# Will this change to a Trainium2 kernel pass its check?

The kernel runs 3 model parts in a row (pe, gru, lumina) on the 8 cores of one Trainium2 chip. It is written with Tile and Bass and kept as a source tree under src/, which a build step joins into one file. The check builds it, runs it in the instruction-level simulator with the race detector on, and compares the outputs with a reference. The source before the change passes.

## The change

~~~diff
--- a/src/lumina/bound.py
+++ b/src/lumina/bound.py
@@ -15,11 +15,11 @@
         s.ls.up(v.tensor_tensor(out=t["lgs"][:, 2:3], in0=t["lgs"][:, 0:1], in1=t["lgs"][:, 1:2], op=ALU.add))
 def spread(nc, a, t, s):
     s.ls.wait(nc.tensor, 1)
-    s.lp.up(nc.tensor.matmul(a.bank(3, 1, at=120), lhsT=t["ones"][0:1, :], rhs=t["lgs"][:, 2:3], start=True, stop=True))
+    s.lp.up(nc.tensor.matmul(a.bank(0, 1, at=120), lhsT=t["ones"][0:1, :], rhs=t["lgs"][:, 2:3], start=True, stop=True))
 def store(nc, a, t, s):
     v, sb = nc.vector, t["lsb"]
     s.lp.wait(v, 1)
-    s.lb.wait(v, s.lb.up(v.tensor_copy(sb[:, 2:3], a.bank(3, 1, at=120))))
+    s.lb.wait(v, s.lb.up(v.tensor_copy(sb[:, 2:3], a.bank(0, 1, at=120))))
     s.lb.wait(v, s.lb.up(v.tensor_scalar(sb[:, 3:4], sb[:, 2:3], LIMIT, None, ALU.is_le)))
     s.lb.up(v.tensor_scalar(sb[:, 0:1], sb[:, 3:4], c.SCALE, None, ALU.mult))
     s.lb.up(v.scalar_tensor_tensor(sb[:, 1:2], sb[:, 2:3], -PER_SQUARE, sb[:, 3:4], ALU.mult, ALU.mult))
--- a/src/lumina/fold.py
+++ b/src/lumina/fold.py
@@ -5,23 +5,23 @@
 def head_vectors(nc, a, t, k, s, stream, tk):
     for ticket in tk["lg"]:
         stream.need(nc.tensor, ticket)
-    s.gt.up(nc.tensor.transpose(a.bank_bf(3, 4, at=160)[:, 0:3], t["lgrow"][:, :], k.ident[0:3, 0:3]))
+    s.gt.up(nc.tensor.transpose(a.bank_bf(0, 4, at=160)[:, 0:3], t["lgrow"][:, :], k.ident[0:3, 0:3]))
 def biases(nc, a, t, s, stream, tk):
     s.mc.wait(nc.tensor, 1)
     for ticket in tk["lqkv"]:
         stream.need(nc.tensor, ticket)
     for col, at, m, p in BIASES:
         for ch in range(c.K):
-            last = nc.tensor.matmul(a.bank(3, 1, rows=slice(p, p + m), at=100 + col), lhsT=t["lwraw"][:, ch, at : at + m], rhs=t["modb"][:, ch : ch + 1], start=ch == 0, stop=ch == c.K - 1, skip_group_check=True)
+            last = nc.tensor.matmul(a.bank(0, 1, rows=slice(p, p + m), at=100 + col), lhsT=t["lwraw"][:, ch, at : at + m], rhs=t["modb"][:, ch : ch + 1], start=ch == 0, stop=ch == c.K - 1, skip_group_check=True)
     for ch in range(c.K):
-        last = nc.tensor.matmul(a.bank(3, 192, rows=slice(0, 1), at=256), lhsT=t["modb"][:, ch : ch + 1], rhs=t["lwraw"][:, ch, 384:576], start=ch == 0, stop=ch == c.K - 1, skip_group_check=True)
+        last = nc.tensor.matmul(a.bank(0, 192, rows=slice(0, 1), at=256), lhsT=t["modb"][:, ch : ch + 1], rhs=t["lwraw"][:, ch, 384:576], start=ch == 0, stop=ch == c.K - 1, skip_group_check=True)
     s.bt.up(last)
 def store(nc, a, t, s):
     s.bt.wait(nc.vector, 1)
     s.gt.wait(nc.vector, 1)
-    nc.vector.tensor_copy(t["lgv"][:, 0:3], a.bank_bf(3, 4, at=160)[:, 0:3])
-    nc.vector.tensor_copy(t["lbias"][:, 0:3], a.bank(3, 3, at=100))
-    s.bs.up(nc.vector.tensor_copy(t["lbv"][:, :], a.bank(3, 192, rows=slice(0, 1), at=256)))
+    nc.vector.tensor_copy(t["lgv"][:, 0:3], a.bank_bf(0, 4, at=160)[:, 0:3])
+    nc.vector.tensor_copy(t["lbias"][:, 0:3], a.bank(0, 3, at=100))
+    s.bs.up(nc.vector.tensor_copy(t["lbv"][:, :], a.bank(0, 192, rows=slice(0, 1), at=256)))
 def projections(nc, t, s, stream, tk):
     v = nc.vector
     for ticket in tk["lqkv"]:
--- a/src/lumina/mod.py
+++ b/src/lumina/mod.py
@@ -35,10 +35,10 @@
     return every[:, :, :]
 def columns(nc, a, t, k, s, stream, ticket):
     stream.need(nc.tensor, ticket)
-    s.mt.up(nc.tensor.transpose(a.bank(3, 72), t["modrow"][:, :], k.ident32[0:72, 0:72]))
+    s.mt.up(nc.tensor.transpose(a.bank(0, 72), t["modrow"][:, :], k.ident32[0:72, 0:72]))
 def store_columns(nc, a, t, s):
     s.mt.wait(nc.vector, 1)
-    ps = a.bank(3, 72)
+    ps = a.bank(0, 72)
     nc.vector.tensor_copy(t["modT"][:, :], ps)
     nc.vector.tensor_copy(t["modb"][:, :], ps)
     s.mc.up(nc.vector.tensor_scalar(t["scaleT"][:, :], ps, 1.0, None, ALU.add))
--- a/src/pe/mlp_section.py
+++ b/src/pe/mlp_section.py
@@ -21,17 +21,16 @@
         tk |= l_load.mlp_down(nc, t, ins, stream)
         for m in range(mlp.M):
             mlp.up(nc, a, t, s, stream, tk, m)
-            if m == 20:
+            if m == 24:
                 tables.transpose(nc, a, t, k, s)
-                fold.head_vectors(nc, a, t, k, s, stream, tk)
-                bound.spread(nc, a, t, s)
-                mod.columns(nc, a, t, k, s, stream, row)
-            if m == 24:
-                fold.biases(nc, a, t, s, stream, tk)
-        for sem in (s.lc, s.mc, s.bs, s.lf2):
-            sem.wait(nc.tensor, 1)
-        for n in range(2):
-            mlp.down_g(nc, a, t, s, stream, tk, n)
+        s.ge.wait(nc.tensor, mlp.M - 3)
+        fold.head_vectors(nc, a, t, k, s, stream, tk)
+        bound.spread(nc, a, t, s)
+        mod.columns(nc, a, t, k, s, stream, row)
+        s.lc.wait(nc.tensor, 1)
+        mlp.down_g(nc, a, t, s, stream, tk, 0)
+        fold.biases(nc, a, t, s, stream, tk)
+        mlp.down_g(nc, a, t, s, stream, tk, 1)
         for m in range(mlp.M):
             mlp.gelu(nc, a, t, s, m)
             if m == 14:
@@ -40,11 +39,11 @@
         bound.squares(nc, t, s, stream, tk)
         tables.store(nc, a, t, s)
         mod.store_columns(nc, a, t, s)
+        fold.projections(nc, t, s, stream, tk)
+        drive.selectors(nc, t, k, s)
+        mlp.finish(nc, a, t, s, "g", 0)
         fold.store(nc, a, t, s)
         bound.store(nc, a, t, s)
-        fold.projections(nc, t, s, stream, tk)
-        drive.selectors(nc, t, k, s)
-        for n in range(2):
-            mlp.finish(nc, a, t, s, "g", n)
-        close(nc, a, s, done, "dve act pe", [(s.ge, ["hid", 0, 2]), (s.y, ["y_g"])], [every])
+        mlp.finish(nc, a, t, s, "g", 1)
+        close(nc, a, s, done, "dve act pe", [(s.ge, ["hid", 2]), (s.y, ["y_g"])], [every])
 
~~~

## Review

The change moves PSUM work from bank 3 to bank 0 and reorders the PE and DVE streams in src/pe/mlp_section.py. What does the whole section look like before the change, and which helpers does it call?

~~~text
$ cat -n src/pe/mlp_section.py | sed -n '1,60p'
1	from src.common.sems import Sems, close
2	from src.gru import drive
3	from src.gru import load as gru_load
4	from src.lumina import bound, fold, mod, tables
5	from src.lumina import load as l_load
6	from src.pe import ln_m, mlp
7	def section(tc, a, t, k, ins, stream, tk, every):
8	    nc = tc.nc
9	    s = Sems(tc, "pm", own="ge y fin", pe="mt gt bt lt lp up dn", act="ld", dve="mc bs lf lw lc fy se xm lq ls lb lf2")
10	    done = {}
11	    a.used.clear()
12	    with tc.tile_critical(name="pe_mlp", done=done):
13	        tk |= gru_load.small(nc, t, ins, stream)
14	        row = stream.load(nc.sync, t["modrow"][:, :], every.rearrange("r o (c p) -> (r o c) p", p=128))
15	        s.up.wait(nc.sync, mlp.M // 2)
16	        tk |= gru_load.w_in(nc, t, ins, stream)
17	        s.up.wait(nc.sync, mlp.M)
18	        tk |= gru_load.weights(nc, t, ins, stream)
19	        s.lw.wait(nc.sync, 1)
20	        s.bt.wait(nc.sync, 1)
21	        tk |= l_load.mlp_down(nc, t, ins, stream)
22	        for m in range(mlp.M):
23	            mlp.up(nc, a, t, s, stream, tk, m)
24	            if m == 20:
25	                tables.transpose(nc, a, t, k, s)
26	                fold.head_vectors(nc, a, t, k, s, stream, tk)
27	                bound.spread(nc, a, t, s)
28	                mod.columns(nc, a, t, k, s, stream, row)
29	            if m == 24:
30	                fold.biases(nc, a, t, s, stream, tk)
31	        for sem in (s.lc, s.mc, s.bs, s.lf2):
32	            sem.wait(nc.tensor, 1)
33	        for n in range(2):
34	            mlp.down_g(nc, a, t, s, stream, tk, n)
35	        for m in range(mlp.M):
36	            mlp.gelu(nc, a, t, s, m)
37	            if m == 14:
38	                tables.duplicate(nc, t, s, stream, tk)
39	        ln_m.residual(nc, t, s)
40	        bound.squares(nc, t, s, stream, tk)
41	        tables.store(nc, a, t, s)
42	        mod.store_columns(nc, a, t, s)
43	        fold.store(nc, a, t, s)
44	        bound.store(nc, a, t, s)
45	        fold.projections(nc, t, s, stream, tk)
46	        drive.selectors(nc, t, k, s)
47	        for n in range(2):
48	            mlp.finish(nc, a, t, s, "g", n)
49	        close(nc, a, s, done, "dve act pe", [(s.ge, ["hid", 0, 2]), (s.y, ["y_g"])], [every])
~~~

The section shows up in a loop over mlp.M followed by down_g. What are UP_BANKS and M in src/pe/mlp.py, and which waits stand in up, gelu, down_g and finish?

~~~text
$ cat -n src/pe/mlp.py | sed -n '1,60p'
1	from concourse import mybir
2	from src.pe import config as c
3	from src.pe.proj import OWN, bc
4	AF = mybir.ActivationFunctionType
5	ALU = mybir.AluOpType
6	M = c.HIDDEN // 128
7	UP_BANKS = (0, 1, 4, 5)
8	LATE = 16
9	ORDER = tuple(range(LATE, M)) + tuple(range(LATE))
10	def up(nc, a, t, s, stream, tk, m):
11	    pe = nc.tensor
12	    half, at = m // 16, 128 * (m % 16)
13	    if m % 16 == 0:
14	        for ticket in tk["w_up", half]:
15	            stream.need(pe, ticket)
16	    s.ge.wait(pe, m - 3)
17	    ps = a.bank(UP_BANKS[m % 4], 160)
18	    for ch in range(c.K):
19	        last = pe.matmul(ps, lhsT=t[f"w_up{half}"][:, ch, at : at + 128], rhs=t["h2T"][:, ch, :], start=ch == 0, stop=ch == c.K - 1)
20	    s.up.up(last)
21	def gelu(nc, a, t, s, m):
22	    s.up.wait(nc.scalar, m + 1)
23	    s.ge.up(nc.scalar.activation(t["hid"][:, m, :], a.bank(UP_BANKS[m % 4], 160), AF.Gelu_apprx_tanh, bias=t["vec"][:, 16 + m : 17 + m]))
24	def down_g(nc, a, t, s, stream, tk, n):
25	    for i, m in enumerate(ORDER):
26	        s.ge.wait(nc.tensor, m + 1)
27	        stream.need(nc.tensor, tk["w_down"][m // 4])
28	        last = nc.tensor.matmul(a.bank(2 + n, rows=slice(0, 96)), lhsT=t["hid"][:, m, 0:96], rhs=t["w_down"][:, m, 512 * n : 512 * n + 512], start=i == 0, stop=i == M - 1)
29	    s.dn.up(last)
30	def down_e(nc, a, t, i):
31	    m = ORDER[i]
32	    for n in range(2):
33	        last = nc.tensor.matmul(a.bank(6, rows=slice(64 * n, 64 * n + 64)), lhsT=t["hid"][:, m, 96:160], rhs=t["w_down"][:, m, 512 * n : 512 * n + 512], start=i == 0, stop=i == M - 1)
34	    return last
35	def finish(nc, a, t, s, own, n=0):
36	    rows, cols = slice(0, OWN[own]), slice(512 * n, 512 * n + 512)
37	    if own == "g":
38	        s.dn.wait(nc.vector, n + 1)
39	        s.xm.wait(nc.vector, 2)
40	    tmp = t["bb_" + own][:, cols]
41	    s.fy.up(nc.vector.tensor_tensor(out=tmp, in0=a.bank(2 + n if own == "g" else 6, rows=rows), in1=bc(t, own, 2)[:, cols], op=ALU.mult))
42	    s.fy.wait(nc.vector, s.fy.count())
43	    s.y.up(nc.vector.tensor_tensor(out=t["y_" + own][:, cols], in0=t["xb_" + own][:, cols], in1=tmp, op=ALU.add))
~~~

src/pe/mlp.py shows that bank 0 takes up step m when m % 4 is 0, and that down_g waits on ge and on the w_down tickets; M is c.HIDDEN // 128. Where do w_down, lwraw and mlp_down occur in src/?

~~~text
$ grep -rnE 'w_down|lwraw|mlp_down|HIDDEN|lgrow' src
src/main.py:6:    return cols | vecs | {"gru_h0": (MESH, None), "lumina_w_down": (MESH, None)}
src/pe/config.py:1:ROWS, D, HEADS, HEAD, HIDDEN = 1280, 1024, 16, 64, 4096
src/pe/mlp.py:6:M = c.HIDDEN // 128
src/pe/mlp.py:27:        stream.need(nc.tensor, tk["w_down"][m // 4])
src/pe/mlp.py:28:        last = nc.tensor.matmul(a.bank(2 + n, rows=slice(0, 96)), lhsT=t["hid"][:, m, 0:96], rhs=t["w_down"][:, m, 512 * n : 512 * n + 512], start=i == 0, stop=i == M - 1)
src/pe/mlp.py:33:        last = nc.tensor.matmul(a.bank(6, rows=slice(64 * n, 64 * n + 64)), lhsT=t["hid"][:, m, 96:160], rhs=t["w_down"][:, m, 512 * n : 512 * n + 512], start=i == 0, stop=i == M - 1)
src/pe/front.py:96:        tk["w_down"] = load.down(nc, t, ins, stream, 1)
src/pe/plan.py:12:    "w_down": ("A", 0, (128, 32, 1024), BF),
src/pe/mlp_section.py:21:        tk |= l_load.mlp_down(nc, t, ins, stream)
src/pe/back.py:47:        tk["w_down"] = load.down(nc, t, ins, stream, 0) + tk["w_down"]
src/pe/load.py:45:    w = ins["pe_w_down"].rearrange("(c p) n -> p c n", p=128)
src/pe/load.py:46:    return [stream.load(nc.sync, t["w_down"][:, 4 * m : 4 * m + 4, :], w[:, 4 * m : 4 * m + 4, :]) for m in range(4 * part, 4 * part + 4)]
src/lumina/config.py:1:D, HEADS, HEAD, HIDDEN = 1536, 3, 64, 512
src/lumina/mlp.py:26:    for ticket in tk["lw_down"]:
src/lumina/mlp.py:30:        last = nc.tensor.matmul(a.bank(3 * u + n), lhsT=t["lhid"][:, m, 128 * u : 128 * u + 128], rhs=t["lw_down"][:, m, 512 * n : 512 * n + 512], start=m == 0, stop=m == 3)
src/lumina/plan.py:8:    "lwraw": ("C", 0, (128, 12, 576), BF),
src/lumina/plan.py:9:    "lgrow": ("C", 13824, (3, 128), BF),
src/lumina/plan.py:34:    "lw_down": ("C", 0, (128, 4, 1536), BF),
src/lumina/fold.py:8:    s.gt.up(nc.tensor.transpose(a.bank_bf(3, 4, at=160)[:, 0:3], t["lgrow"][:, :], k.ident[0:3, 0:3]))
src/lumina/fold.py:15:            last = nc.tensor.matmul(a.bank(3, 1, rows=slice(p, p + m), at=100 + col), lhsT=t["lwraw"][:, ch, at : at + m], rhs=t["modb"][:, ch : ch + 1], start=ch == 0, stop=ch == c.K - 1, skip_group_check=True)
src/lumina/fold.py:17:        last = nc.tensor.matmul(a.bank(3, 192, rows=slice(0, 1), at=256), lhsT=t["modb"][:, ch : ch + 1], rhs=t["lwraw"][:, ch, 384:576], start=ch == 0, stop=ch == c.K - 1, skip_group_check=True)
src/lumina/fold.py:31:        s.lf.up(v.tensor_scalar(t["lwqkv"][:, q, :], t["lwraw"][:, q, :], t["scaleT"][:, 12 + q : 13 + q], None, ALU.mult))
src/lumina/fold.py:35:        last = v.scalar_tensor_tensor(out, t["lwraw"][:, 6 + q, :], t["scaleT"][:, 18 + q : 19 + q], out, ALU.mult, ALU.add)
src/lumina/load.py:14:        k["lqkv"].append(stream.load(sp, t["lwraw"][:, :, 192 * m : 192 * m + 192], ins[name].rearrange("(c p) n -> p c n", p=128)))
src/lumina/load.py:15:    k["lg"] = [stream.load(sp, t["lgrow"][row : row + 1, 64 * j : 64 * j + 64], ins[f"lumina_g_{x}n"][:].partition_broadcast(1))
src/lumina/load.py:20:def mlp_down(nc, t, ins, stream):
src/lumina/load.py:21:    return {"lw_down": [stream.load(nc.sync, t["lw_down"][:, :, :], ins["lumina_w_down"].rearrange("(c p) n -> p c n", p=128))]}
~~~

src/pe/mlp.py gave the wait lines of up and down_g. The change also moves fold.biases, head_vectors and projections; which waits, increments and tiles does src/lumina/fold.py hold?

~~~text
$ cat -n src/lumina/fold.py | sed -n '1,60p'
1	from concourse import mybir
2	from src.lumina import config as c
3	ALU = mybir.AluOpType
4	BIASES = ((0, 0, 128, 0), (1, 192, 128, 0), (2, 128, 64, 0), (2, 320, 64, 64))
5	def head_vectors(nc, a, t, k, s, stream, tk):
6	    for ticket in tk["lg"]:
7	        stream.need(nc.tensor, ticket)
8	    s.gt.up(nc.tensor.transpose(a.bank_bf(3, 4, at=160)[:, 0:3], t["lgrow"][:, :], k.ident[0:3, 0:3]))
9	def biases(nc, a, t, s, stream, tk):
10	    s.mc.wait(nc.tensor, 1)
11	    for ticket in tk["lqkv"]:
12	        stream.need(nc.tensor, ticket)
13	    for col, at, m, p in BIASES:
14	        for ch in range(c.K):
15	            last = nc.tensor.matmul(a.bank(3, 1, rows=slice(p, p + m), at=100 + col), lhsT=t["lwraw"][:, ch, at : at + m], rhs=t["modb"][:, ch : ch + 1], start=ch == 0, stop=ch == c.K - 1, skip_group_check=True)
16	    for ch in range(c.K):
17	        last = nc.tensor.matmul(a.bank(3, 192, rows=slice(0, 1), at=256), lhsT=t["modb"][:, ch : ch + 1], rhs=t["lwraw"][:, ch, 384:576], start=ch == 0, stop=ch == c.K - 1, skip_group_check=True)
18	    s.bt.up(last)
19	def store(nc, a, t, s):
20	    s.bt.wait(nc.vector, 1)
21	    s.gt.wait(nc.vector, 1)
22	    nc.vector.tensor_copy(t["lgv"][:, 0:3], a.bank_bf(3, 4, at=160)[:, 0:3])
23	    nc.vector.tensor_copy(t["lbias"][:, 0:3], a.bank(3, 3, at=100))
24	    s.bs.up(nc.vector.tensor_copy(t["lbv"][:, :], a.bank(3, 192, rows=slice(0, 1), at=256)))
25	def projections(nc, t, s, stream, tk):
26	    v = nc.vector
27	    for ticket in tk["lqkv"]:
28	        stream.need(v, ticket)
29	    s.mc.wait(v, 1)
30	    for q in range(c.K1):
31	        s.lf.up(v.tensor_scalar(t["lwqkv"][:, q, :], t["lwraw"][:, q, :], t["scaleT"][:, 12 + q : 13 + q], None, ALU.mult))
32	    for q in range(c.K1):
33	        s.lf.wait(v, q + 1)
34	        out = t["lwqkv"][:, q, :]
35	        last = v.scalar_tensor_tensor(out, t["lwraw"][:, 6 + q, :], t["scaleT"][:, 18 + q : 19 + q], out, ALU.mult, ALU.add)
36	    s.lw.up(last)
~~~

lwraw lies in C at 0 for 13824 bytes (12 x 576 x 2) and lw_down in C at 0, so src/pe/mlp_section.py lines 19 and 20 guard that overwrite by lw and bt. The file src/common/sems.py is imported by line 1 of src/pe/mlp_section.py. What do Sems (with own) and close do with the list that lost its entry 0, and what does each wait compare?

~~~text
$ cat -n src/common/sems.py | sed -n '1,80p'
1	ENGINES = {"pe": "tensor", "act": "scalar", "dve": "vector", "pool": "gpsimd"}
2	class Sem:
3	    def __init__(self, tc, name):
4	        self.sem = tc.alloc_semaphore(name)
5	        self.n = self.base = 0
6	        self.seen = {}
7	    def rebase(self):
8	        self.base = self.n
9	        return self
10	    def count(self):
11	        return self.n - self.base
12	    def up(self, inst, by=1):
13	        inst.then_inc(self.sem, by)
14	        self.n += by
15	        return self.count()
16	    def wait(self, engine, value):
17	        key = str(engine.engine)
18	        value += self.base
19	        if value > self.base and value > self.seen.get(key, 0):
20	            engine.wait_ge(self.sem, value)
21	            self.seen[key] = value
22	class Sems:
23	    banks = {}
24	    def __init__(self, tc, section, own="", **by_engine):
25	        for name in own.split():
26	            setattr(self, name, Sem(tc, f"{section}_{name}"))
27	        for engine, names in by_engine.items():
28	            bank = self.banks.setdefault((id(tc), engine), [])
29	            for i, name in enumerate(names.split()):
30	                if i == len(bank):
31	                    bank.append(Sem(tc, f"{engine}_{i}"))
32	                assert not hasattr(self, name), name
33	                setattr(self, name, bank[i].rebase())
34	def close(nc, a, s, done, engines, early=(), dram=(), most=None, late=()):
35	    named = [n for _, names in early for n in names]
36	    for sem, names in early:
37	        done[(sem.sem, sem.n)] = a.whole(*names)
38	    if most:
39	        done[(most.sem, most.n)] = a.touched(*named, *late)
40	    for e in engines.split():
41	        s.fin.up(getattr(nc, ENGINES[e]).drain(fusable=True))
42	    done[(s.fin.sem, s.fin.n)] = (a.whole(*late) if most else a.touched(*named)) + list(dram)
~~~

Which banks do transpose and store of src/lumina/tables.py use, and which tiles does duplicate write, now that transpose follows up step 24?

~~~text
$ cat -n src/lumina/tables.py | sed -n '1,30p'
1	from src.common import rope
2	def duplicate(nc, t, s, stream, tk):
3	    for ticket in tk["lcs"]:
4	        stream.need(nc.scalar, ticket)
5	    for j in range(2):
6	        for h in range(2):
7	            last = rope.duplicate(nc, t["lcs"], t["lcsdup"], 2, j, h)
8	    s.ld.up(last)
9	def transpose(nc, a, t, k, s):
10	    s.ld.wait(nc.tensor, 1)
11	    for j in range(2):
12	        for n in range(2):
13	            last = rope.transpose(nc, t["lcsdup"], j, n, 2, n, k.ident, a.bank(2, 256, at=256 * j))
14	    s.lt.up(last)
15	def store(nc, a, t, s):
16	    s.lt.wait(nc.vector, 1)
17	    for j, out in enumerate(("cosL", "sinL")):
18	        dst = t[out][:, :].rearrange("p (s m i) -> p s m i", s=8, m=2)
19	        last = nc.vector.tensor_copy(dst, a.bank(2, 256, at=256 * j).rearrange("p (m s i) -> p s m i", m=2, s=8))
20	    s.lc.up(last)
~~~

The diff shows only part of src/lumina/bound.py. Who waits and increments ls, lq, lp, lb and lf2, and which of these did the deleted PE wait loop (lc, mc, bs, lf2) cover?

~~~text
$ cat -n src/lumina/bound.py | sed -n '1,40p'
1	from concourse import mybir
2	from src.lumina import config as c
3	ALU = mybir.AluOpType
4	AX = mybir.AxisListType
5	PER_SQUARE = c.SCALE * c.HEAD / 2 * (1 + 1 / 64)
6	LIMIT = 21.5 / PER_SQUARE
7	def squares(nc, t, s, stream, tk):
8	    v = nc.vector
9	    for ticket in tk["lg"]:
10	        stream.need(v, ticket)
11	    g = t["lgp"]
12	    s.lq.wait(v, s.lq.up(v.tensor_tensor(out=g[:, :], in0=g[:, :], in1=g[:, :], op=ALU.mult)))
13	    with nc.allow_low_precision("a bound, with a margin of 1/64"):
14	        s.lq.wait(v, s.lq.up(v.tensor_reduce(out=t["lgs"][:, 0:2], in_=g[:, :].rearrange("p (h d) -> p h d", h=2), axis=AX.X, op=ALU.max)))
15	        s.ls.up(v.tensor_tensor(out=t["lgs"][:, 2:3], in0=t["lgs"][:, 0:1], in1=t["lgs"][:, 1:2], op=ALU.add))
16	def spread(nc, a, t, s):
17	    s.ls.wait(nc.tensor, 1)
18	    s.lp.up(nc.tensor.matmul(a.bank(3, 1, at=120), lhsT=t["ones"][0:1, :], rhs=t["lgs"][:, 2:3], start=True, stop=True))
19	def store(nc, a, t, s):
20	    v, sb = nc.vector, t["lsb"]
21	    s.lp.wait(v, 1)
22	    s.lb.wait(v, s.lb.up(v.tensor_copy(sb[:, 2:3], a.bank(3, 1, at=120))))
23	    s.lb.wait(v, s.lb.up(v.tensor_scalar(sb[:, 3:4], sb[:, 2:3], LIMIT, None, ALU.is_le)))
24	    s.lb.up(v.tensor_scalar(sb[:, 0:1], sb[:, 3:4], c.SCALE, None, ALU.mult))
25	    s.lb.up(v.scalar_tensor_tensor(sb[:, 1:2], sb[:, 2:3], -PER_SQUARE, sb[:, 3:4], ALU.mult, ALU.mult))
26	    s.lf2.up(v.tensor_scalar(t["lflag"][:, :], sb[0:1, 2:3], LIMIT, None, ALU.is_gt))
~~~

The diff shows mod.columns moved to bank 0 without its surroundings. What do columns and store_columns wait on in src/lumina/mod.py?

~~~text
$ cat -n src/lumina/mod.py | sed -n '1,60p'
1	from concourse import mybir
2	from src.common import exchange
3	from src.common.arena import F32
4	from src.lumina import config as c
5	AF = mybir.ActivationFunctionType
6	ALU = mybir.AluOpType
7	def turn_cond(nc, a, t, k, s, stream, tk):
8	    stream.need(nc.tensor, tk["cond"])
9	    s.ct.up(nc.tensor.transpose(a.bank_bf(6, 12), t["lvrow"][:, :], k.ident[0:12, 0:12]))
10	def product(nc, a, t, s, stream, tk, chunks):
11	    s.cs.wait(nc.tensor, 1)
12	    for ch in chunks:
13	        stream.need(nc.tensor, tk["w_mod"][ch // 4])
14	        for n in range(3):
15	            last = nc.tensor.matmul(a.bank(7, c.W, rows=slice(32 * n, 32 * n + 1)), lhsT=t["condb"][:, ch : ch + 1], rhs=t["w_mod"][:, ch, c.W * n : c.W * n + c.W], start=ch == 0, stop=False)
16	    if ch == c.K - 1:
17	        s.md.up(last)
18	def silu(nc, a, t, s):
19	    s.ct.wait(nc.scalar, 1)
20	    s.cs.up(nc.scalar.activation(t["condb"][:, :], a.bank_bf(6, 12), AF.Silu))
21	def bias(nc, a, t, s, stream, tk):
22	    for n in range(3):
23	        row = slice(32 * n, 32 * n + 1)
24	        stream.need(nc.tensor, tk["b_mod"][n])
25	        last = nc.tensor.matmul(a.bank(7, c.W, rows=row), lhsT=t["ones"][row, 0:1], rhs=t["bmod"][row, :], start=False, stop=True)
26	    s.mb.up(last)
27	def store(nc, a, t, s):
28	    s.mb.wait(nc.scalar, 1)
29	    for n in range(3):
30	        row = slice(32 * n, 32 * n + 1)
31	        s.mv.up(nc.scalar.copy(t["modv"][row, :], a.bank(7, c.W, rows=row)))
32	def gather(tc, t):
33	    every = tc.nc.dram_tensor("mod_all", [8, 3, c.W], F32)
34	    exchange.gather(tc, every[:, :, :], t["modv"][0:65:32, :], "R p f -> S R p f")
35	    return every[:, :, :]
36	def columns(nc, a, t, k, s, stream, ticket):
37	    stream.need(nc.tensor, ticket)
38	    s.mt.up(nc.tensor.transpose(a.bank(3, 72), t["modrow"][:, :], k.ident32[0:72, 0:72]))
39	def store_columns(nc, a, t, s):
40	    s.mt.wait(nc.vector, 1)
41	    ps = a.bank(3, 72)
42	    nc.vector.tensor_copy(t["modT"][:, :], ps)
43	    nc.vector.tensor_copy(t["modb"][:, :], ps)
44	    s.mc.up(nc.vector.tensor_scalar(t["scaleT"][:, :], ps, 1.0, None, ALU.add))
~~~

close hands names to a.whole and a.touched. In src/common/arena.py, what do bank, bank_bf, whole and touched compute, and do integers name bank pairs?

~~~text
$ cat -n src/common/arena.py | sed -n '1,60p'
1	from concourse import mybir
2	BF = mybir.dt.bfloat16
3	F32 = mybir.dt.float32
4	I32 = mybir.dt.int32
5	SIZE = {BF: 2, F32: 4, I32: 4}
6	REGIONS = {"A": (0, 65536), "B": (65536, 65536), "C": (131072, 16384), "D": (147456, 65344)}
7	TOTAL = 212800
8	BANK = 512
9	class Tensors(dict):
10	    def __init__(self, used):
11	        super().__init__()
12	        self.used = used
13	    def __getitem__(self, name):
14	        self.used.add(name)
15	        return super().__getitem__(name)
16	class Arena:
17	    def __init__(self, nc):
18	        self.nc = nc
19	        base = -(-nc.sbuf_base // 32) * 32
20	        self.slab = nc.alloc_sbuf_tensor("arena_slab", [128, TOTAL], mybir.dt.uint8)
21	        self.base = base
22	        self.pairs = [nc.alloc_psum_tensor(f"banks{2 * i}{2 * i + 1}", [128, 2 * BANK], F32) for i in range(4)]
23	        self.used = set()
24	        self.t = Tensors(self.used)
25	    def place(self, plan):
26	        for name, (region, offset, shape, dtype) in plan.items():
27	            start, room = REGIONS[region]
28	            size = SIZE[dtype]
29	            for n in shape[1:]:
30	                size *= n
31	            assert offset % 32 == 0 and offset + size <= room, (name, offset, size, room)
32	            assert name not in self.t, name
33	            self.t[name] = self.nc.alloc_sbuf_tensor_at(name, list(shape), dtype, offset=self.base + start + offset)
34	        return self.t
35	    def bank(self, i, cols=BANK, rows=slice(0, 128), at=0):
36	        start = BANK * (i % 2) + at
37	        assert start + cols <= 2 * BANK
38	        self.used.add(i // 2)
39	        return self.pairs[i // 2][rows, start : start + cols]
40	    def bank_bf(self, i, cols=2 * BANK, rows=slice(0, 128), at=0):
41	        return self.bank(i, cols // 2, rows, at // 2).bitcast(BF)
42	    def whole(self, *names):
43	        out = []
44	        for n in names:
45	            x = self.pairs[n] if isinstance(n, int) else dict.__getitem__(self.t, n)
46	            out.append(x[tuple(slice(None) for _ in x.shape)])
47	        return out
48	    def touched(self, *but):
49	        names = [n for n in self.used if n not in but]
50	        return self.whole(*sorted(names, key=str))
~~~

Units: bank 0 now holds columns 0-71, bf16 160-163 (f32 80-81), 100-102, 120 and 256-447, disjoint. close was read: entry 0 named bank pair 0 as released at the final ge count, and now falls to fin. Sem.up is monotone. Who else in src/ increments or waits on ge, bt, gt, lp, mc, bs, lc, lw, dn and xm?

~~~text
$ grep -rnE 's\.(ge|bt|gt|lp|mc|bs|lc|lw|dn|xm|lf2|mt)\.(up|wait)' src
src/pe/mlp.py:16:    s.ge.wait(pe, m - 3)
src/pe/mlp.py:23:    s.ge.up(nc.scalar.activation(t["hid"][:, m, :], a.bank(UP_BANKS[m % 4], 160), AF.Gelu_apprx_tanh, bias=t["vec"][:, 16 + m : 17 + m]))
src/pe/mlp.py:26:        s.ge.wait(nc.tensor, m + 1)
src/pe/mlp.py:29:    s.dn.up(last)
src/pe/mlp.py:38:        s.dn.wait(nc.vector, n + 1)
src/pe/mlp.py:39:        s.xm.wait(nc.vector, 2)
src/pe/ln_m.py:87:        s.xm.up(nc.vector.tensor_tensor(out=t["xb_" + own][:, :], in0=t["xb_" + own][:, :], in1=t["bb_" + own][:, :], op=ALU.add))
src/pe/mlp_section.py:19:        s.lw.wait(nc.sync, 1)
src/pe/mlp_section.py:20:        s.bt.wait(nc.sync, 1)
src/gru/section.py:44:        s.dn.wait(nc.sync, 1)
src/gru/section.py:46:        s.dn.wait(nc.sync, 2)
src/gru/section.py:66:                s.dn.wait(nc.vector, 2)
src/gru/section.py:88:            s.dn.up(last)
src/lumina/proj.py:27:    s.xm.up(v.tensor_tensor(out=t["lxm"][:, :], in0=t["gyl"][:, :], in1=t["lt32"][:, :], op=ALU.add))
src/lumina/proj.py:28:    s.xm.wait(v, 1)
src/lumina/tables.py:20:    s.lc.up(last)
src/lumina/bound.py:18:    s.lp.up(nc.tensor.matmul(a.bank(3, 1, at=120), lhsT=t["ones"][0:1, :], rhs=t["lgs"][:, 2:3], start=True, stop=True))
src/lumina/bound.py:21:    s.lp.wait(v, 1)
src/lumina/bound.py:26:    s.lf2.up(v.tensor_scalar(t["lflag"][:, :], sb[0:1, 2:3], LIMIT, None, ALU.is_gt))
src/lumina/mod.py:38:    s.mt.up(nc.tensor.transpose(a.bank(3, 72), t["modrow"][:, :], k.ident32[0:72, 0:72]))
src/lumina/mod.py:40:    s.mt.wait(nc.vector, 1)
src/lumina/mod.py:44:    s.mc.up(nc.vector.tensor_scalar(t["scaleT"][:, :], ps, 1.0, None, ALU.add))
src/lumina/fold.py:8:    s.gt.up(nc.tensor.transpose(a.bank_bf(3, 4, at=160)[:, 0:3], t["lgrow"][:, :], k.ident[0:3, 0:3]))
src/lumina/fold.py:10:    s.mc.wait(nc.tensor, 1)
src/lumina/fold.py:18:    s.bt.up(last)
src/lumina/fold.py:20:    s.bt.wait(nc.vector, 1)
src/lumina/fold.py:21:    s.gt.wait(nc.vector, 1)
src/lumina/fold.py:24:    s.bs.up(nc.vector.tensor_copy(t["lbv"][:, :], a.bank(3, 192, rows=slice(0, 1), at=256)))
src/lumina/fold.py:29:    s.mc.wait(v, 1)
src/lumina/fold.py:36:    s.lw.up(last)
~~~

The src grep showed one increment of ge, in src/pe/mlp.py line 23. The bank, byte, count and order hazards are closed by read lines. Does the changed kernel pass the check?

## Verdict

1. The change moves the Lumina results on PE from bank 3 to bank 0, after the last up, and puts fold.biases between the two down_g halves.
2. Bank 0 overwrite: UP_BANKS gives bank 0 to m = 28 last. PE now waits ge 32 - 3 = 29, which gelu(28) on ACT raises (src/pe/mlp.py 23, the only increment of ge). Closed.
3. Columns inside bank 0: 0-71, 80-81, 100-102, 120 and 256-447 are disjoint; DVE reads wait on mt, gt, bt and lp.
4. Lost waits bs, lf2: they guarded bank 3 against down_g 1. Its reads have moved to bank 0. Bank 2 keeps lc after tables.store.
5. Release: pair 0 leaves the ge list; close puts touched tiles at fin, after the DVE drain.
6. Loads: lw_down over lwraw still waits lw and bt.
7. Cycle: DVE reaches finish 0 after mc, needing dn 1; down_g 0 needs lc, ge and w_down, loaded in pe_front and pe_back. Then biases needs mc, and fold.store needs bt. No cycle.

Forecast: passes.

## The check

~~~text
tile_stack_pe_gru_lumina.py: 49 modules, 2156 lines
Relative error of output 0 in the simulator: 3.133e-03
Relative error of output 1 in the simulator: 4.551e-03
Relative error of output 2 in the simulator: 4.994e-03
1 passed
~~~

## What the pass rests on

The check passed, with relative errors from 3.133e-03 to 4.994e-03. The new PE wait of ge at mlp.M - 3 decides the reuse of bank 0. Is an order lost if that wait is lowered by one, to the 28 that up step 31 already awaited?

The PE wait on ge at 29 guards bank 0: gelu(28) on ACT reads columns 0-159 there, and its increment is the 29th. Up step 31 awaits ge 28, so with mlp.M - 4 Sem.wait emits nothing. fold.head_vectors then writes columns 80-81 of bank 0, with only PE order and its lg tickets ahead of it, none of which follows gelu(28). The kernel should fail with a data race between the ACT read and that PE write, whatever the timing of the run.

~~~diff
--- a/src/pe/mlp_section.py
+++ b/src/pe/mlp_section.py
@@ -23,7 +23,7 @@
             mlp.up(nc, a, t, s, stream, tk, m)
             if m == 24:
                 tables.transpose(nc, a, t, k, s)
-        s.ge.wait(nc.tensor, mlp.M - 3)
+        s.ge.wait(nc.tensor, mlp.M - 4)
         fold.head_vectors(nc, a, t, k, s, stream, tk)
         bound.spread(nc, a, t, s)
         mod.columns(nc, a, t, k, s, stream, row)
~~~

The build likely succeeds and the simulator stops with RaceCondition on PSUM pair banks01, between the gelu(28) activation on ACT and the head_vectors transpose on PE.

~~~text
tile_stack_pe_gru_lumina.py: 49 modules, 2156 lines
E   concourse.bass_interp.WorkerRaceCondition: Worker process crashed during simulation: 1 (exit code 1), 2 (exit code 1), 3 (exit code 1), 4 (exit code 1), 5 (exit code 1), 6 (exit code 1), 7 (exit code 1), 8 (exit code 1)
E   Worker 1 raised bass_rust.PsumBankConflict: PSUM bank conflict (core 0): PE WRITE(banks01) and the earlier Activation READ(banks01) both use PSUM bank 0, partitions 0-31, and nothing orders them: the earlier instruction is Activation instruction #115 and engine PE is only synchronized with Activation instructions through #114. Two engines may not access one 2048-byte PSUM bank within the same 32-partition quadrant at the same time, reads included and whether or not their bytes overlap (here partitions 0-127 on Activation and 0-127 on PE): the bank is one single-ported RAM per partition and the hardware does not arbitrate. On trn2 the NEFF runs to completion and NRT reports TRAINIUM_NC_ERROR_TYPE_PSUM_COLLISION (NRT_EXEC_COMPLETED_WITH_ERR, code 1004), a colliding read can return corrupted data and a colliding Activation or DVE write is mostly dropped; measured for every pairing of a PE write, an Activation read or write and a DVE read or write in one block, clean across quadrants and across banks. Order the two with a semaphore wait, or put them on different banks. (neuron-cc's s
E   Prior Instruction I-2659 : ACT Activation wait:S[pe_5]>=36 out=[dt.bfloat16@timed_kernel/hid_163_set+4480:[[5120, 128], [1, 160]]] in=[dt.float32@banks01_set:[[1024, 128], [1, 160]], dt.float32@timed_kernel/vec_122_set+44:[[48, 128], [1, 1]], 1, 0] func=ActivationFunctionType.Gelu_apprx_tanh  update:S[pm_ge]++1 layer=timed_kernel
E   Current Instruction I-2455 :  PE Matmult wait:S[load_SP_11]>=80 out=[dt.bfloat16@banks01_set+160:[[2048, 128], [1, 3]]] in=[dt.bfloat16@timed_kernel/cst_96_set:[[640, 3], [1, 3]], dt.bfloat16@timed_kernel/lgrow_176_set:[[128, 3], [1, 128]]] start_tensor_calc=True stop_tensor_calc=True is_transpose=True tile_size=(32, 128) tile_position=(0, 0)  update:S[pe_1]++1 layer=timed_kernel
E   Prior READ AP: PhysicalAccessPattern(ap=[[1024, 128], [1, 160]], offset=0, dtype=dt.float32, dynamic_ap_info=None, memref='banks01', memsetref='banks01_set', shape_register=None, bass_ap=None)
E   Current WRITE AP: PhysicalAccessPattern(ap=[[2048, 128], [1, 3]], offset=160, dtype=dt.bfloat16, dynamic_ap_info=None, memref='banks01', memsetref='banks01_set', shape_register=None, bass_ap=None)
E   Prior Instruction Traceback:
E     File "test_sim_stack_pe_gru_lumina.py", line 1161, in test_tile_stack_pe_gru_lumina
E       _rtest()
E     File "test_sim_stack_pe_gru_lumina.py", line 867, in test_tile_stack_pe_gru_lumina
E       _ret = tile_stack_pe_gru_lumina_kernel(tc, ins, outs)
E     File "src/main.py:8, in tile_stack_pe_gru_lumina_kernel
E       schedule__run(tc, ins, outs)
E     File "src/schedule.py:40, in schedule__run
E       pe_mlp_section__section(tc, a, t, k, ins, stream, tk, every)
E     File "src/pe/mlp_section.py:35, in pe_mlp_section__section
E       pe_mlp__gelu(nc, a, t, s, m)
E     File "src/pe/mlp.py:23, in pe_mlp__gelu
E       s.ge.up(nc.scalar.activation(t["hid"][:, m, :], a.bank(pe_mlp__UP_BANKS[m % 4], 160), pe_mlp__AF.Gelu_apprx_tanh, bias=t["vec"][:, 16 + m : 17 + m]))
E   Current Instruction Traceback:
E     File "test_sim_stack_pe_gru_lumina.py", line 1161, in test_tile_stack_pe_gru_lumina
E       _rtest()
E     File "test_sim_stack_pe_gru_lumina.py", line 867, in test_tile_stack_pe_gru_lumina
E       _ret = tile_stack_pe_gru_lumina_kernel(tc, ins, outs)
E     File "src/main.py:8, in tile_stack_pe_gru_lumina_kernel
E       schedule__run(tc, ins, outs)
E     File "src/schedule.py:40, in schedule__run
E       pe_mlp_section__section(tc, a, t, k, ins, stream, tk, every)
E     File "src/pe/mlp_section.py:27, in pe_mlp_section__section
E       lumina_fold__head_vectors(nc, a, t, k, s, stream, tk)
E     File "src/lumina/fold.py:8, in lumina_fold__head_vectors
E       s.gt.up(nc.tensor.transpose(a.bank_bf(0, 4, at=160)[:, 0:3], t["lgrow"][:, :], k.ident[0:3, 0:3]))
E   (The other workers' errors are in this exception's `raised`, and on stderr.)
1 failed
~~~

## Why

The change passes with PE waiting in src/pe/mlp_section.py for ge to reach mlp.M - 3, or 29, before fold.head_vectors writes bank 0. The 29th increment comes from gelu(28) on ACT, the last reader of an up result in that bank. With mlp.M - 4 the run stopped with PsumBankConflict between that ACT read (hid offset 4480 = 28 x 160) and the PE transpose of lgrow. The runs do not isolate the dropped waits on bs and lf2, nor the release of pair 0 at fin.

In these runs the lgrow transpose held in bank 3, which no gelu of this section reads, and in bank 0 behind a PE wait for ge 29; it failed in bank 0 when PE had awaited ge only to 28.

Read before the verdict: src/pe/mlp_section.py:1-60, src/pe/mlp.py:1-60, src/lumina/fold.py:1-60, src/common/sems.py:1-80, src/lumina/tables.py:1-30, src/lumina/bound.py:1-40, src/lumina/mod.py:1-60, src/common/arena.py:1-60.
